# Will this change to a Trainium2 kernel pass its check?

The kernel runs 3 model parts in a row (stable3, qwenmoe, mobilellm) on the 8 cores of one Trainium2 chip. It is written with Tile and Bass and kept as a source tree under src/, which a build step joins into one file. The check builds it, runs it in the instruction-level simulator with the race detector on, and compares the outputs with a reference. The source before the change passes.

## The change

~~~diff
--- a/src/mobilellm/config.py
+++ b/src/mobilellm/config.py
@@ -31,7 +31,8 @@
     out = []
     for name in ("gate", "up"):
         src = ins[f"mobilellm_w_{name}"].rearrange("(k p) n -> p k n", p=128)
-        out.append(Load(f"mo_{name}", [128, TILES, 384], lambda t, src=src: [(t[:], src)]))
+        w3 = ins[f"mobilellm_w_{name}"].rearrange("(r f) n -> r f n", f=144)[:, 128:144]
+        out.append(Load(f"mo_{name}", [128, TILES, 384], lambda t, src=src, w3=w3: [(t[:, 0:8], src[:, 0:8]), (t[:, 8, :], w3)]))
     wd = ins["mobilellm_w_down"].rearrange("(k p) n -> p k n", p=128)
     return out + [Load("mo_down", [128, HID, D], lambda t: [(t[:], wd)])]
 
~~~

## Review

The change splits the gate and up weight loads in src/mobilellm/config.py: k-tiles 0 to 7 keep the old source view, and k-tile 8 is now read through a new view with f=144. This read is to show how TILES, HID and D are defined around the changed lines.

~~~text
$ cat -n src/mobilellm/config.py | sed -n '1,60p'
1	from src.common.stream import Load
2	D, MINE = 1152, 144
3	SEQ, GROUPS, HEADS, E = 6, 6, 3, 64
4	PAIRS = SEQ * GROUPS // 2
5	PITCH = 134
6	KEYS = 193
7	NEW = 96
8	TILES = 9
9	HID = 3
10	ROWS_MINE = [(0, 128), (128, 16)]
11	PROJECT = (0, 1, 2, 3, 4)
12	XT, SQ = 7, 6
13	KEY_FLIP = (5, 6)
14	def loads_project(ins):
15	    def pieces(t):
16	        out = []
17	        for i, (first, rows) in enumerate(ROWS_MINE):
18	            at = 0
19	            for name, width in (("q", D), ("k", 384), ("v", 384)):
20	                out.append((t[:rows, i, at:at + width], ins[f"mobilellm_w_{name}"][first:first + rows, :]))
21	                at += width
22	        return out
23	    return [Load("mo_qkv", [128, 2, 1920], pieces)]
24	def loads_past(ins, name):
25	    src = ins[f"mobilellm_{name}_past"].rearrange("b g (p h) e -> p (b g) (h e)", h=2)
26	    return [Load(f"mo_{name}", [96, 36, 128], lambda t: [(t[:], src)])]
27	def loads_out(ins):
28	    src = ins["mobilellm_w_o"].rearrange("(k p) n -> p k n", p=128)
29	    return [Load(f"mo_o{m}", [128, 3, D], lambda t, m=m: [(t[:], src[:, 3 * m:3 * m + 3])]) for m in range(3)]
30	def loads_mlp(ins):
31	    out = []
32	    for name in ("gate", "up"):
33	        src = ins[f"mobilellm_w_{name}"].rearrange("(k p) n -> p k n", p=128)
34	        out.append(Load(f"mo_{name}", [128, TILES, 384], lambda t, src=src: [(t[:], src)]))
35	    wd = ins["mobilellm_w_down"].rearrange("(k p) n -> p k n", p=128)
36	    return out + [Load("mo_down", [128, HID, D], lambda t: [(t[:], wd)])]
~~~

Lines 2 and 8 give D=1152, MINE=144 and TILES=9, so the new view has 8 groups of 144 rows and takes rows 128 to 143 of each. The question is which lines use mo_gate, mo_up, loads_mlp, the w_gate and w_up inputs, TILES or MINE.

~~~text
$ grep -rnE 'mo_gate|mo_up|mo_\{|loads_mlp|w_gate|w_up|\bTILES\b|\bMINE\b|ROWS_MINE|mobilellm_w_' src
src/qwenmoe/experts.py:31:    freed.wait(nc.scalar, kit.stream.count_of(f"qw_gate{e}1"))
src/qwenmoe/experts.py:38:    freed.wait(nc.vector, kit.stream.count_of(f"qw_up{e}1"))
src/qwenmoe/config.py:5:TILES = 16
src/qwenmoe/layer.py:20:        kit.stream.name_tensors(sec, "qw_gate00", upto)
src/stable3/config.py:4:TILES = CHUNKS * J
src/stable3/gate_up.py:2:from src.stable3.config import CHUNKS, GATE, HID, J, TILES, UP
src/stable3/gate_up.py:21:                                      start=k == 0 and m % 4 == 0, stop=k == TILES - 1, skip_group_check=True)
src/mobilellm/config.py:2:D, MINE = 1152, 144
src/mobilellm/config.py:8:TILES = 9
src/mobilellm/config.py:10:ROWS_MINE = [(0, 128), (128, 16)]
src/mobilellm/config.py:17:        for i, (first, rows) in enumerate(ROWS_MINE):
src/mobilellm/config.py:20:                out.append((t[:rows, i, at:at + width], ins[f"mobilellm_w_{name}"][first:first + rows, :]))
src/mobilellm/config.py:26:    return [Load(f"mo_{name}", [96, 36, 128], lambda t: [(t[:], src)])]
src/mobilellm/config.py:28:    src = ins["mobilellm_w_o"].rearrange("(k p) n -> p k n", p=128)
src/mobilellm/config.py:30:def loads_mlp(ins):
src/mobilellm/config.py:33:        src = ins[f"mobilellm_w_{name}"].rearrange("(k p) n -> p k n", p=128)
src/mobilellm/config.py:34:        out.append(Load(f"mo_{name}", [128, TILES, 384], lambda t, src=src: [(t[:], src)]))
src/mobilellm/config.py:35:    wd = ins["mobilellm_w_down"].rearrange("(k p) n -> p k n", p=128)
src/mobilellm/mlp.py:3:from src.mobilellm.config import HID, SEQ, TILES
src/mobilellm/mlp.py:12:            w = stream.wait(nc.tensor, f"mo_{name}")
src/mobilellm/mlp.py:14:                for k in range(TILES):
src/mobilellm/mlp.py:16:                                          start=k == 0, stop=k == TILES - 1)
src/mobilellm/mlp.py:17:            stream.free(mm, f"mo_{name}")
src/mobilellm/mlp.py:18:        freed.wait(nc.scalar, stream.count_of("mo_gate"))
src/mobilellm/mlp.py:21:        freed.wait(nc.vector, stream.count_of("mo_up"))
src/mobilellm/mlp.py:25:        for k in range(TILES):
src/mobilellm/mlp.py:36:        rest = TILES - SPLIT
src/mobilellm/mlp.py:43:        stream.name_tensors(sec, "mo_gate", "mo_down")
src/mobilellm/project.py:3:from src.mobilellm.config import MINE, PROJECT, ROWS_MINE, SQ, XT
src/mobilellm/project.py:9:        for i, (first, rows) in enumerate(ROWS_MINE):
src/mobilellm/project.py:16:        for i, (first, rows) in enumerate(ROWS_MINE):
src/mobilellm/project.py:19:        for i, (first, rows) in enumerate(ROWS_MINE):
src/mobilellm/project.py:22:        for i, (first, rows) in enumerate(ROWS_MINE):
src/mobilellm/project.py:29:            for i, (first, rows) in enumerate(ROWS_MINE):
src/mobilellm/project.py:38:        for i, (first, rows) in enumerate(ROWS_MINE):
src/mobilellm/out.py:3:from src.mobilellm.config import D, SEQ, TILES
src/mobilellm/out.py:14:                for k in range(TILES):
src/mobilellm/out.py:15:                    mm = nc.tensor.matmul(ps[:, k:54:TILES], lhsT=w[:, h, 128 * k:128 * k + 128], rhs=mem["mt"][:, 3 * m + h, :],
src/mobilellm/out.py:24:                                         in1=mem["gm"][:].rearrange("p (o k) -> p o k", o=1).broadcast_to([128, SEQ, TILES]), op=ALU.mult)
src/mobilellm/out.py:35:                                               in1=mem["r4"][:].rearrange("p (t o) -> p t o", o=1).broadcast_to([128, SEQ, TILES]), op=ALU.mult))
(55 lines in all)
~~~

The list names src/mobilellm/mlp.py line 12 as a wait on the gate and up loads and lines 14 and 16 as parts of the k loop. This read is to show which activation columns each weight k-tile multiplies, and how the file counts and frees the loads.

~~~text
$ cat -n src/mobilellm/mlp.py | sed -n '1,60p'
1	from src.common.kit import ACT, ALU
2	from src.common.lines import section
3	from src.mobilellm.config import HID, SEQ, TILES
4	GATE, UP, DOWN = 0, 1, (2, 4)
5	SPLIT = 5
6	def run(kit):
7	    nc, mem, stream = kit.nc, kit.mem, kit.stream
8	    pe, act, dve, freed = (kit.lines[n] for n in ("pe", "act", "dve", "freed"))
9	    h = mem["h4_all"][:].rearrange("p r (k t) -> p k r t", t=SEQ)
10	    with section(kit, "mo_mlp") as sec:
11	        for name, b in (("gate", GATE), ("up", UP)):
12	            w = stream.wait(nc.tensor, f"mo_{name}")
13	            for m in range(HID):
14	                for k in range(TILES):
15	                    mm = nc.tensor.matmul(mem.bank[b][:, 48 * m:48 * m + 48], lhsT=w[:, k, 128 * m:128 * m + 128], rhs=h[:, k],
16	                                          start=k == 0, stop=k == TILES - 1)
17	            stream.free(mm, f"mo_{name}")
18	        freed.wait(nc.scalar, stream.count_of("mo_gate"))
19	        silu = act.inc(nc.scalar.activation(out=mem["silu4"][:], in_=mem.bank[GATE][:, 0:144], func=ACT.Silu))
20	        act.wait(nc.vector, silu)
21	        freed.wait(nc.vector, stream.count_of("mo_up"))
22	        hid = dve.inc(nc.vector.tensor_tensor(out=mem["hid4"][:].rearrange("p m t -> p (m t)"), in0=mem["silu4"][:], in1=mem.bank[UP][:, 0:144], op=ALU.mult))
23	        w = stream.wait(nc.tensor, "mo_down")
24	        dve.wait(nc.tensor, hid)
25	        for k in range(TILES):
26	            b, at = (DOWN[0], 48 * k) if k < SPLIT else (DOWN[1], 48 * (k - SPLIT))
27	            for m in range(HID):
28	                mm = nc.tensor.matmul(mem.bank[b][:, at:at + 48], lhsT=w[:, m, 128 * k:128 * k + 128], rhs=mem["hid4"][:, m, :], start=m == 0, stop=m == HID - 1)
29	            if k == SPLIT - 1:
30	                first = pe.inc(mm)
31	        stream.free(mm, "mo_down")
32	        part = mem["part4"][:].rearrange("p (s t k) -> p k s t", s=8, t=SEQ)
33	        pe.wait(nc.vector, first)
34	        a = dve.inc(nc.vector.tensor_copy(out=part[:, 0:SPLIT], in_=mem.bank[DOWN[0]][:, 0:48 * SPLIT].rearrange("p (k s t) -> p k s t", k=SPLIT, s=8)))
35	        freed.wait(nc.scalar, stream.count_of("mo_down"))
36	        rest = TILES - SPLIT
37	        c = act.inc(nc.scalar.copy(out=part[:, SPLIT:], in_=mem.bank[DOWN[1]][:, 0:48 * rest].rearrange("p (k s t) -> p k s t", k=rest, s=8)))
38	        for line, count in ((dve, a), (act, c)):
39	            for name in ("h4_all", "silu4", "hid4", "part4"):
40	                sec.ends(line, count, mem[name])
41	            for b in (GATE, UP, *DOWN):
42	                sec.ends(line, count, mem.bank[b])
43	        stream.name_tensors(sec, "mo_gate", "mo_down")
~~~

The grep also named src/mobilellm/out.py lines 14, 15, 24 and 35, where TILES bounds the k loop, strides the columns at line 15 and is a broadcast width. This read is to show which row of the hidden state each partition and k column of the MLP activation holds.

~~~text
$ cat -n src/mobilellm/out.py | sed -n '1,50p'
1	from src.common.kit import ALU, AX
2	from src.common.lines import section
3	from src.mobilellm.config import D, SEQ, TILES
4	OUT, SUM = 3, 6
5	def run(kit):
6	    nc, mem, stream = kit.nc, kit.mem, kit.stream
7	    pe, dve, pool, freed = (kit.lines[n] for n in ("pe", "dve", "pool", "freed"))
8	    x2, st = mem["x2"], mem["stat"]
9	    with section(kit, "mo_out") as sec:
10	        ps = mem.bank[OUT]
11	        for m in range(3):
12	            w = stream.wait(nc.tensor, f"mo_o{m}")
13	            for h in range(3):
14	                for k in range(TILES):
15	                    mm = nc.tensor.matmul(ps[:, k:54:TILES], lhsT=w[:, h, 128 * k:128 * k + 128], rhs=mem["mt"][:, 3 * m + h, :],
16	                                          start=m == h == k == 0, stop=m == h == 2, skip_group_check=True)
17	            stream.free(mm, f"mo_o{m}")
18	        freed.wait(nc.vector, stream.count_of("mo_o2"))
19	        added = dve.inc(nc.vector.tensor_tensor(out=x2[:], in0=ps[:, 0:54], in1=mem["xt_own"][:], op=ALU.add))
20	        dve.wait(nc.vector, added)
21	        dve.wait(nc.vector, dve.inc(nc.vector.tensor_tensor(out=mem["sq4"][:], in0=x2[:], in1=x2[:], op=ALU.mult)))
22	        summed = dve.inc(nc.vector.tensor_reduce(out=st[:, 50:56], in_=mem["sq4"][:].rearrange("p (t k) -> p t k", t=SEQ), axis=AX.X, op=ALU.add))
23	        gained = nc.vector.tensor_tensor(out=mem["xg4"][:].rearrange("p (t k) -> p t k", t=SEQ), in0=x2[:].rearrange("p (t k) -> p t k", t=SEQ),
24	                                         in1=mem["gm"][:].rearrange("p (o k) -> p o k", o=1).broadcast_to([128, SEQ, TILES]), op=ALU.mult)
25	        gained = dve.inc(gained)
26	        dve.wait(nc.tensor, summed)
27	        total = pe.inc(nc.tensor.matmul(mem.bank[SUM][:, 0:6], lhsT=kit.c32["ones"], rhs=st[:, 50:56], start=True, stop=True))
28	        pe.wait(nc.vector, total)
29	        var = dve.inc(nc.vector.tensor_scalar(out=st[:, 56:62], in0=mem.bank[SUM][:, 0:6], scalar1=1.0 / D, scalar2=1e-6, op0=ALU.mult, op1=ALU.add))
30	        dve.wait(nc.gpsimd, var)
31	        rstd = pool.inc(nc.gpsimd.tensor_tensor(out=mem["r4"][:], in0=st[:, 56:62], in1=mem["minus_half"][:, 0:6], op=ALU.pow))
32	        pool.wait(nc.vector, rstd)
33	        dve.wait(nc.vector, gained)
34	        done = dve.inc(nc.vector.tensor_tensor(out=mem["h4"][:].rearrange("p (k t) -> p t k", t=SEQ), in0=mem["xg4"][:].rearrange("p (t k) -> p t k", t=SEQ),
35	                                               in1=mem["r4"][:].rearrange("p (t o) -> p t o", o=1).broadcast_to([128, SEQ, TILES]), op=ALU.mult))
36	        for name in ("mt", "x2", "xt_own", "sq4", "stat", "xg4", "gm", "r4", "h4", "minus_half", "tab32"):
37	            sec.ends(dve, done, mem[name])
38	        for b in (OUT, SUM):
39	            sec.ends(dve, done, mem.bank[b])
40	        stream.name_tensors(sec, "mo_o0", "mo_o2")
~~~

src/mobilellm/out.py lines 15 and 34 place row 128*k+p at partition p, column k; mlp.py lines 9 to 16 pair that column with weight tile k. New hazards: k-tile 8 holds other rows, shapes differ, or two pieces change a semaphore count or queue. src/mobilellm/config.py line 1 imports Load from src/common/stream.py. This read is to show how a Load with two pieces is issued: which queues, how many semaphore increments each piece brings, and what count the waits use.

~~~text
$ cat -n src/common/stream.py | sed -n '1,80p'
1	from dataclasses import dataclass, field
2	from src.common.arena import RING, size_of
3	from src.common.kit import BF16
4	from src.common.lines import Line
5	SEMS = 16
6	@dataclass
7	class Load:
8	    name: str
9	    shape: list
10	    pieces: object
11	    tensor: object = None
12	    ready: int = 0
13	    line: object = None
14	    after: int = -1
15	    dmas: list = field(default_factory=list)
16	class Stream:
17	    def __init__(self, kit, loads):
18	        self.kit, self.loads, self.issued, self.released = kit, loads, 0, 0
19	        self.by_name = {ld.name: ld for ld in loads}
20	        self.lines = [Line(kit.tc, f"load{i}") for i in range(SEMS)]
21	        for line in self.lines:
22	            kit.lines[line.name] = line
23	        self.freed = kit.lines["freed"] = Line(kit.tc, "freed")
24	        self.plan()
25	    def plan(self):
26	        at, spans, counts = 0, [], [0] * SEMS
27	        for i, ld in enumerate(self.loads):
28	            n = size_of(ld.shape, BF16)
29	            if at + n > RING:
30	                at = 0
31	            ld.tensor = self.kit.mem.put(f"w{i}", ld.shape, BF16, self.kit.mem.ring_at + at)
32	            over = [k for k, (a, b) in enumerate(spans) if a < at + n and at < b]
33	            ld.after = max([i - SEMS] + over)
34	            spans.append((at, at + n))
35	            at += n
36	            ld.line, ld.dmas = self.lines[i % SEMS], ld.pieces(ld.tensor)
37	            counts[i % SEMS] += 16 * len(ld.dmas)
38	            ld.ready = counts[i % SEMS]
39	        for i in range(1, len(self.loads)):
40	            self.loads[i].after = max(self.loads[i].after, self.loads[i - 1].after)
41	    def issue(self, upto, hold=None):
42	        sync = self.kit.nc.sync
43	        if hold:
44	            hold[0].wait(sync, hold[1])
45	        last = self.loads.index(self.by_name[upto])
46	        while self.issued <= last:
47	            ld = self.loads[self.issued]
48	            if ld.after >= 0:
49	                self.freed.wait(sync, ld.after + 1)
50	            for dst, src in ld.dmas:
51	                count = ld.line.inc(sync.dma_start(out=dst, in_=src), 16)
52	            assert count == ld.ready
53	            self.issued += 1
54	    def wait(self, engine, name):
55	        ld = self.by_name[name]
56	        ld.line.wait(engine, ld.ready)
57	        return ld.tensor
58	    def free(self, inst, name):
59	        assert self.loads[self.released].name == name, (name, self.loads[self.released].name)
60	        self.released += 1
61	        self.freed.inc(inst)
62	    def count_of(self, name):
63	        return self.loads.index(self.by_name[name]) + 1
64	    def name_tensors(self, sec, first, last):
65	        a, b = (self.loads.index(self.by_name[n]) for n in (first, last))
66	        for i in range(a, b + 1):
67	            ld = self.loads[i]
68	            if i < self.released:
69	                sec.ends(self.freed, i + 1, ld.tensor)
70	            elif i < self.issued:
71	                sec.ends(ld.line, ld.ready, ld.tensor)
~~~

src/common/stream.py lines 36 to 38 and 50 to 52 count 16 per piece and lines 54 to 57 wait for the total, so both pieces are counted. Still open: the destination has shape 128 by 384 and the source 8 by 16 by 384. The reading of mlp.py and out.py gives row 128*k+p only if the inputs keep natural row order. This grep is to show what reference.py says about the mobilellm gate, up and output weights, including any reordering of rows.

~~~text
$ grep -rnE mobilellm reference.py
8:kernel_name = 'stack_stable3_qwenmoe_mobilellm'
24:    return {'stable3_x': _draw(ks[0], (96, 2560), 1.0, 0.0), 'stable3_g_m': _draw(ks[1], (2560,), 0.1, 1.0), 'stable3_b_m': _draw(ks[2], (2560,), 0.1, 0.0), 'stable3_w_gate': _draw(ks[3], (2560, 6912), 0.019764, 0.0), 'stable3_w_up': _draw(ks[4], (2560, 6912), 0.019764, 0.0), 'stable3_w_down': _draw(ks[5], (6912, 25
33:def _turn_mobilellm(v, cos, sin):
56:def _mobilellm(x, g_a, w_q, w_k, w_v, k_past, v_past, w_o, g_m, w_gate, w_up, w_down, cos, sin):
62:    q = _turn_mobilellm(q, cos[:, None, None, :], sin[:, None, None, :])
63:    k = _turn_mobilellm(k, cos[:, None, :], sin[:, None, :])
76:def reference(stable3_x, stable3_g_m, stable3_b_m, stable3_w_gate, stable3_w_up, stable3_w_down, qwenmoe_g_m, qwenmoe_w_gate, qwenmoe_w_up, qwenmoe_w_down, qwenmoe_w_sg, qwenmoe_w_su, qwenmoe_w_sd, qwenmoe_gates, mobilellm_g_a, mobilellm_w_q, mobilellm_w_k, mobilellm_w_v, mobilellm_k_past, mobilellm_v_past, mobilell
79:    y2 = _mobilellm(y1[:48, :1152], mobilellm_g_a, mobilellm_w_q, mobilellm_w_k, mobilellm_w_v, mobilellm_k_past, mobilellm_v_past, mobilellm_w_o, mobilellm_g_m, mobilellm_w_gate, mobilellm_w_up, mobilellm_w_down, mobilellm_cos, mobilellm_sin)
~~~

The reference grep showed _mobilellm at line 56 and the inputs at line 24, without the sharding. This read is to show the row order of w_gate and w_up in reference.py.

~~~text
$ cat -n reference.py | sed -n '1,80p'
1	"""3 layers in a row; each one after the first takes a block of the output before it, and every output is returned.
2	1. The MLP half of one StableLM-3B-4E1T layer on 96 tokens.
3	2. The expert half of one Qwen1.5-MoE-style layer on 96 tokens.
4	3. One MobileLLM-600M layer, one new token for each of 48 sequences with a cache of 192.
5	"""
6	import jax
7	import jax.numpy as jnp
8	kernel_name = 'stack_stable3_qwenmoe_mobilellm'
9	
10	def _draw(key, shape, scale, shift):
11	    return (shift + scale * jax.random.normal(key, shape, jnp.float32)).astype(jnp.bfloat16)
12	
13	def _gates(key, tokens, experts, picks):
14	    logits = jax.random.normal(key, (tokens, experts), jnp.float32)
15	    cut = jnp.sort(logits, axis=-1)[:, experts - picks][:, None]
16	    return jax.nn.softmax(jnp.where(logits >= cut, logits, -jnp.inf), axis=-1)
17	
18	def _angles(first, count, width, base):
19	    steps = base ** (-jnp.arange(0, width, 2, dtype=jnp.float32) / width)
20	    return jnp.arange(first, first + count, dtype=jnp.float32)[:, None] * steps[None, :]
21	
22	def setup_inputs():
23	    ks = jax.random.split(jax.random.key(0), 29)
24	    return {'stable3_x': _draw(ks[0], (96, 2560), 1.0, 0.0), 'stable3_g_m': _draw(ks[1], (2560,), 0.1, 1.0), 'stable3_b_m': _draw(ks[2], (2560,), 0.1, 0.0), 'stable3_w_gate': _draw(ks[3], (2560, 6912), 0.019764, 0.0), 'stable3_w_up': _draw(ks[4], (2560, 6912), 0.019764, 0.0), 'stable3_w_down': _draw(ks[5], (6912, 2560), 0.012028, 0.0), 'qwenmoe_g_m': _draw(ks[8], (2048,), 0.1, 1.0), 'qwenmoe_w_gate': _draw(ks[9], (12, 2048, 704), 0.022097, 0.0), 'qwenmoe_w_up': _draw(ks[10], (12, 2048, 704), 0.022097, 0.0), 'qwenmoe_w_down': _draw(ks[11], (12, 704, 2048), 0.037689, 0.0), 'qwenmoe_w_sg': _draw(ks[12], (2048, 2816), 0.022097, 0.0), 'qwenmoe_w_su': _draw(ks[13], (2048, 2816), 0.022097, 0.0), 'qwenmoe_w_sd': _draw(ks[14], (2816, 2048), 0.018844, 0.0), 'qwenmoe_gates': _gates(ks[15], 96, 12, 4).astype(jnp.bfloat16), 'mobilellm_g_a': _draw(ks[17], (1152,), 0.1, 1.0), 'mobilellm_w_q': _draw(
25	
26	def _ln(v, gain, bias, eps):
27	    c = v - jnp.mean(v, axis=-1, keepdims=True)
28	    return c * jax.lax.rsqrt(jnp.mean(c * c, axis=-1, keepdims=True) + eps) * gain + bias
29	
30	def _rms(v, gain, eps):
31	    return v * jax.lax.rsqrt(jnp.mean(v * v, axis=-1, keepdims=True) + eps) * gain
32	
33	def _turn_mobilellm(v, cos, sin):
34	    n = cos.shape[-1]
35	    lo, hi, rest = (v[..., :n].copy(), v[..., n:2 * n].copy(), v[..., 2 * n:].copy())
36	    return jnp.concatenate([lo * cos - hi * sin, hi * cos + lo * sin, rest], axis=-1)
37	
38	def _stable3(x, g_m, b_m, w_gate, w_up, w_down):
39	    x, g_m, b_m, w_gate, w_up, w_down = (a.astype(jnp.float32) for a in (x, g_m, b_m, w_gate, w_up, w_down))
40	    h = _ln(x, g_m, b_m, 1e-06)
41	    hid = jax.nn.silu(h @ w_gate) * (h @ w_up)
42	    y = hid @ w_down
43	    x = x + y
44	    return x.astype(jnp.bfloat16)
45	
46	def _qwenmoe(x, g_m, w_gate, w_up, w_down, w_sg, w_su, w_sd, gates):
47	    x, g_m, w_gate, w_up, w_down, w_sg, w_su, w_sd, gates = (a.astype(jnp.float32) for a in (x, g_m, w_gate, w_up, w_down, w_sg, w_su, w_sd, gates))
48	    h = _rms(x, g_m, 1e-06)
49	    hid = jax.nn.silu(jnp.einsum('td,xdf->xtf', h, w_gate)) * jnp.einsum('td,xdf->xtf', h, w_up)
50	    y = jnp.einsum('tx,xtd->td', gates, jnp.einsum('xtf,xfd->xtd', hid, w_down))
51	    hid = jax.nn.silu(h @ w_sg) * (h @ w_su)
52	    y = y + hid @ w_sd
53	    x = x + y
54	    return x.astype(jnp.bfloat16)
55	
56	def _mobilellm(x, g_a, w_q, w_k, w_v, k_past, v_past, w_o, g_m, w_gate, w_up, w_down, cos, sin):
57	    x, g_a, w_q, w_k, w_v, k_past, v_past, w_o, g_m, w_gate, w_up, w_down, cos, sin = (a.astype(jnp.float32) for a in (x, g_a, w_q, w_k, w_v, k_past, v_past, w_o, g_m, w_gate, w_up, w_down, cos, sin))
58	    h = _rms(x, g_a, 1e-06)
59	    q = (h @ w_q).reshape(48, 6, 3, 64)
60	    k = (h @ w_k).reshape(48, 6, 64)
61	    val = (h @ w_v).reshape(48, 6, 64)
62	    q = _turn_mobilellm(q, cos[:, None, None, :], sin[:, None, None, :])
63	    k = _turn_mobilellm(k, cos[:, None, :], sin[:, None, :])
64	    keys = jnp.concatenate([k_past, k[:, :, None, :]], axis=2)
65	    vals = jnp.concatenate([v_past, val[:, :, None, :]], axis=2)
66	    s = jnp.einsum('bkge,bkse->bkgs', q, keys) * 0.125
67	    mix = jnp.einsum('bkgs,bkse->bkge', jax.nn.softmax(s, axis=-1), vals).reshape(48, 1152)
68	    y = mix @ w_o
69	    x = x + y
70	    h = _rms(x, g_m, 1e-06)
71	    hid = jax.nn.silu(h @ w_gate) * (h @ w_up)
72	    y = hid @ w_down
73	    x = x + y
74	    return x.astype(jnp.bfloat16)
75	
76	def reference(stable3_x, stable3_g_m, stable3_b_m, stable3_w_gate, stable3_w_up, stable3_w_down, qwenmoe_g_m, qwenmoe_w_gate, qwenmoe_w_up, qwenmoe_w_down, qwenmoe_w_sg, qwenmoe_w_su, qwenmoe_w_sd, qwenmoe_gates, mobilellm_g_a, mobilellm_w_q, mobilellm_w_k, mobilellm_w_v, mobilellm_k_past, mobilellm_v_past, mobilellm_w_o, mobilellm_g_m, mobilellm_w_gate, mobilellm_w_up, mobilellm_w_down, mobilellm_cos, mobilellm_sin):
77	    y0 = _stable3(stable3_x, stable3_g_m, stable3_b_m, stable3_w_gate, stable3_w_up, stable3_w_down)
78	    y1 = _qwenmoe(y0[:96, :2048], qwenmoe_g_m, qwenmoe_w_gate, qwenmoe_w_up, qwenmoe_w_down, qwenmoe_w_sg, qwenmoe_w_su, qwenmoe_w_sd, qwenmoe_gates)
79	    y2 = _mobilellm(y1[:48, :1152], mobilellm_g_a, mobilellm_w_q, mobilellm_w_k, mobilellm_w_v, mobilellm_k_past, mobilellm_v_past, mobilellm_w_o, mobilellm_g_m, mobilellm_w_gate, mobilellm_w_up, mobilellm_w_down, mobilellm_cos, mobilellm_sin)
80	    return (y0, y1, y2)
~~~

reference.py lines 71 to 72 contract natural rows without showing the sharding. One open hazard is that the exchange of h4_all changes the row order. This grep is to show where h4, h4_all, xt_own, x2 and gm are placed, written and read in src.

~~~text
$ grep -rnE '\"(h4|h4_all|xt_own|x2|gm|got_a)\"|def (slots_to_all|rows_to_owners)' src
src/mobilellm/mlp.py:9:    h = mem["h4_all"][:].rearrange("p r (k t) -> p k r t", t=SEQ)
src/mobilellm/mlp.py:39:            for name in ("h4_all", "silu4", "hid4", "part4"):
src/mobilellm/finish.py:10:        added = dve.inc(nc.vector.tensor_tensor(out=mem["y2t"][:], in0=mem.bank[SUM][:, 0:54], in1=mem["x2"][:], op=ALU.add))
src/mobilellm/finish.py:16:        for name in ("got4", "y2t", "x2", "y2", "tab16"):
src/mobilellm/out.py:8:    x2, st = mem["x2"], mem["stat"]
src/mobilellm/out.py:19:        added = dve.inc(nc.vector.tensor_tensor(out=x2[:], in0=ps[:, 0:54], in1=mem["xt_own"][:], op=ALU.add))
src/mobilellm/out.py:24:                                         in1=mem["gm"][:].rearrange("p (o k) -> p o k", o=1).broadcast_to([128, SEQ, TILES]), op=ALU.mult)
src/mobilellm/out.py:34:        done = dve.inc(nc.vector.tensor_tensor(out=mem["h4"][:].rearrange("p (k t) -> p t k", t=SEQ), in0=mem["xg4"][:].rearrange("p (t k) -> p t k", t=SEQ),
src/mobilellm/out.py:36:        for name in ("mt", "x2", "xt_own", "sq4", "stat", "xg4", "gm", "r4", "h4", "minus_half", "tab32"):
src/mobilellm/residual.py:13:        dst = mem["xt_own"][:].rearrange("p (t c j) -> p j c t", t=SEQ, c=3)
src/mobilellm/residual.py:17:        for name in ("y1a", "xt_own", "tab16"):
src/schedule.py:51:    with Exchange(kit, mem["got_a"]) as x:
src/schedule.py:52:        x.rows_to_owners(mem["got_a"], mem["part_a"])
src/schedule.py:53:    with Exchange(kit, mem["h4_all"]) as x:
src/schedule.py:59:        x.slots_to_all(mem["h4_all"], mem["h4"])
src/common/outputs.py:8:            mm = nc.tensor.matmul(ps[32 * c:32 * c + 32, 0:384], lhsT=kit.c16["fold12"][:96, :], rhs=mem["got_a"][:, 384 * c:384 * c + 384],
src/common/outputs.py:12:        for name in ("got_a", "y1a", "tab16"):
src/common/arena.py:9:    "got_a": ([96, 1152], BF16), "got_o": ([96, 1408], BF16), "y1a": ([96, 384], BF16), "y1b": ([64, 448], BF16), "y0r": ([32, 512], BF16),
src/common/arena.py:11:    "gm": ([128, 9], F32), "qk": ([128, 384], BF16), "v_new": ([32, 384], BF16), "qt": ([128, 3, 4, 6], BF16),
src/common/arena.py:13:    "mt": ([128, 9, 6], BF16), "xt_own": ([128, 54], BF16), "x2": ([128, 54], F32), "sq4": ([128, 54], F32), "xg4": ([128, 54], F32),
src/common/arena.py:14:    "r4": ([128, 6], F32), "h4": ([128, 54], BF16), "h4_all": ([128, 8, 54], BF16), "silu4": ([128, 144], F32), "hid4": ([128, 3, 48], BF16),
src/common/vectors.py:47:        nc.vector.tensor_copy(out=mem["gm"][:], in_=bank[TURN][:, 66:75])
src/common/vectors.py:55:            for name in ("rows", "gates_in", "gain2", "turn", "turn_parts", "ga", "gm", "gates", "place", "place32", "tab16", "tab32"):
src/common/exchange.py:21:    def rows_to_owners(self, dst, src):
src/common/exchange.py:31:    def slots_to_all(self, dst, src):
~~~

The placement grep names src/mobilellm/residual.py line 13 as the writer view of xt_own with columns split t, c, j. This read is to show which feature index each partition and k column of xt_own takes.

~~~text
$ cat -n src/mobilellm/residual.py | sed -n '1,25p'
1	from src.common.kit import BF16
2	from src.common.lines import section
3	from src.mobilellm.config import SEQ
4	BANK = 5
5	def run(kit):
6	    nc, mem, pe, dve = kit.nc, kit.mem, kit.lines["pe"], kit.lines["dve"]
7	    with section(kit, "mo_residual") as sec:
8	        ps = mem.bank[BANK][:].bitcast(BF16)
9	        for j in range(3):
10	            op = nc.tensor.transpose(ps[:, 96 * j:96 * j + 96], mem["y1a"][:, 128 * j:128 * j + 128], kit.c16["ident"][:96, 0:96])
11	        pe.wait(nc.vector, pe.inc(op))
12	        src = ps[:, 0:288].rearrange("p (j c t) -> p j c t", j=3, c=3)
13	        dst = mem["xt_own"][:].rearrange("p (t c j) -> p j c t", t=SEQ, c=3)
14	        for j in range(3):
15	            done = nc.vector.tensor_copy(out=dst[:, j], in_=src[:, j, :, 0:SEQ])
16	        done = dve.inc(done)
17	        for name in ("y1a", "xt_own", "tab16"):
18	            sec.ends(dve, done, mem[name])
19	        sec.ends(dve, done, mem.bank[BANK])
~~~

residual.py lines 8 to 15 put feature 384*c+128*j+p at partition p, column 3c+j. The same grep names src/common/exchange.py line 31 as slots_to_all, which fills h4_all. This read is to show whether the exchange keeps the partition and k column of h4 or regroups them by 144 rows.

~~~text
$ cat -n src/common/exchange.py | sed -n '1,60p'
1	import concourse.bass as bass
2	from concourse.engine_type import EngineType
3	from concourse.replica_groups import get_cc_xor_peer_info
4	from src.common.kit import CORES, F32
5	ALL = [list(range(CORES))]
6	class Exchange:
7	    def __init__(self, kit, *tensors):
8	        self.kit, self.tensors = kit, tensors
9	        kit.exchanges = getattr(kit, "exchanges", 0) + 1
10	        self.opened = kit.tc.collective(replica_groups=ALL, shared_outs=[t[:] for t in tensors], sems=1, stream=f"x{kit.exchanges}")
11	    def __enter__(self):
12	        self.cc = self.opened.__enter__()
13	        (self.came,) = self.cc.sems
14	        return self
15	    def __exit__(self, *what):
16	        return self.opened.__exit__(*what)
17	    def broadcast(self, dst, src, **pattern):
18	        return self.cc.remote_dma_broadcast_einops(dst, src, remote_sem=self.came, **pattern)
19	    def expect(self, count):
20	        self.cc.wait_inc(self.came, count, acquire=[t[:] for t in self.tensors])
21	    def rows_to_owners(self, dst, src):
22	        n = 0
23	        for half in range(2):
24	            rows = slice(48 * half, 48 * half + 48)
25	            n += self.broadcast(dst[rows, :], src[rows, :], rearrange="R (S t) n -> S (R t) n", sizes={"t": 6})
26	        self.expect(n)
27	    def features_to_owners(self, dst, src, width):
28	        self.expect(self.broadcast(dst[:], src[0:48, :], rearrange="R q (S n) -> S q R n", sizes={"n": width}))
29	    def sequences_to_owners(self, dst, src):
30	        self.expect(self.broadcast(dst[:].bitcast(F32), src[:].bitcast(F32), rearrange="R (S t) n -> S (R t) n", sizes={"t": 6}))
31	    def slots_to_all(self, dst, src):
32	        flat = src[:] if len(src.shape) == 2 else src[:].rearrange("p k t -> p (k t)")
33	        self.expect(self.broadcast(dst[:], flat, repeat="R p f -> S p R f"))
34	    def slots_to_owners(self, dst, src):
35	        self.expect(self.broadcast(dst[:], src[:], rearrange="R p (S f) -> S p R f", sizes={"S": 8}))
36	    def to_rank0(self, pieces):
37	        for arm in self.kit.tc.SwitchCoreId([EngineType.Pool], n=128):
38	            rank = arm.logical % CORES
39	            peer = get_cc_xor_peer_info(arm.logical, rank, node_id_4=arm.node_id_4)
40	            to = {"rid": peer.peer_routing_id, "pnc": peer.peer_pid, "write_sem": self.came.sem}
41	            moves = [([bass.Src(src)], [bass.Dst(place(rank), **to)]) for place, src in pieces]
42	            self.cc.remote_dma_fused([bass.RemoteDMATransfer(pieces=moves, dma_engine_mask=peer.peer_dma_mask)])
43	            if rank == 0:
44	                come = [get_cc_xor_peer_info(arm.logical + r, r, node_id_4=arm.node_id_4).peer_dma_mask for r in range(CORES)]
45	                self.expect(sum(bin(m).count("1") for m in come))
46	def row_pieces(out, src, blocks, width, first=0):
47	    def place(half, n):
48	        return lambda r: out[48 * half + 6 * r:48 * half + 6 * r + 6, first + width * n:first + width * n + width]
49	    return [(place(half, n), src[32 * n + 6 * half:32 * n + 6 * half + 6, 0:width]) for n in range(blocks) for half in range(2)]
~~~

exchange.py line 33 keeps p and f. How each core gets its piece of the weights is still open. This grep is to show where src divides the inputs over the cores and whether any code permutes rows before the kernel.

~~~text
$ grep -rnE 'shard|split|PartitionSpec|permut|reshape|def kernel|n_cores|in_specs|take\(' src
src/main.py:2:from src.common.shards import SHARDS
src/main.py:3:def input_shard_spec():
src/build.py:31:            out |= {(a.asname or a.name).split(".")[0] for a in n.names}
src/build.py:50:            ours = isinstance(n, ast.ImportFrom) and (n.level or (n.module or "").split(".")[0] == "src")
src/build.py:51:            ours = ours or isinstance(n, ast.Import) and any(a.name.split(".")[0] == "src" for a in n.names)
src/build.py:101:                    short = (a.asname or a.name).split(".")[0]
src/build.py:111:            line = self.text.split("\n")[n.lineno - 1].encode()
src/build.py:146:        lines = [x.encode() for x in self.text.rstrip("\n").split("\n")]
~~~

The shard grep names src/common/shards.py through the import in src/main.py line 2. This grep is to show how the mobilellm weights are sharded.

~~~text
$ grep -rnE . src/common/shards.py
1:ALL8 = ("core_a", "core_b", "hbm")
2:PAIRS = ("core_a", "core_b")
3:HALF = "hbm"
4:SHARDS = {
5:    "stable3_w_gate": (None, ALL8),
6:    "stable3_w_up": (None, ALL8),
7:    "stable3_w_down": (ALL8, None),
8:    "qwenmoe_w_gate": (PAIRS, None, HALF),
9:    "qwenmoe_w_up": (PAIRS, None, HALF),
10:    "qwenmoe_w_down": (PAIRS, HALF, None),
11:    "qwenmoe_w_sg": (None, ALL8),
12:    "qwenmoe_w_su": (None, ALL8),
13:    "qwenmoe_w_sd": (ALL8, None),
14:    "qwenmoe_gates": (None, PAIRS),
15:    "mobilellm_g_a": (ALL8,),
16:    "mobilellm_w_q": (ALL8, None),
17:    "mobilellm_w_k": (ALL8, None),
18:    "mobilellm_w_v": (ALL8, None),
19:    "mobilellm_k_past": (ALL8, None, None, None),
20:    "mobilellm_v_past": (ALL8, None, None, None),
21:    "mobilellm_w_gate": (None, ALL8),
22:    "mobilellm_w_up": (None, ALL8),
23:    "mobilellm_w_down": (ALL8, None),
24:}
~~~

shards.py lines 21 and 22 split only the columns of w_gate and w_up, so rows keep natural order. The row order is settled on printed lines. The lines read do not show whether a plain DMA balances 128 partitions against 8 by 16 rows, so a refusal stays open. The question is whether the run gives wrong values or the build refuses the second piece.

## Verdict

1. The change splits mo_gate and mo_up in two. Tiles 0 to 7 keep rows 0 to 1023; partition 16r+f of tile 8 now takes row 144r+128+f, formerly row 1024+16r+f.
2. Memory: stream.py lines 28 to 35 place by shape, which is unchanged, and take overlaps from it. Both pieces follow the wait of lines 48 and 49. Closed.
3. Counts: lines 37 and 38 add 16 per piece, so each load counts 32. Line 52 asserts the total, line 56 waits for it. Early increments of one piece cannot reach it; line 33 makes a load wait for the release of the load 16 earlier on its semaphore. Closed.
4. Row order: shards.py lines 21 and 22 split columns only. residual.py lines 12 to 15 and out.py lines 15 and 34 put feature 128k+p at partition p, column k; exchange.py line 33 keeps that. mlp.py lines 14 to 16 multiply column k by weight tile k. Column 8 therefore needs rows 1024+p.
5. 144r+128+f equals 1024+16r+f at r=7 alone, so 112 of 128 partitions of tile 8 hold other rows, in gate and up. reference.py line 71 contracts natural rows. This fires.
6. Open: the DMA pairs [128, 384] with [8, 16, 384]. The lines read do not decide whether Bass refuses this. Wrong values in the third output weigh most.

Forecast: wrong values.

## The check

~~~text
tile_stack_stable3_qwenmoe_mobilellm.py: 30 modules, 1286 lines
Relative error of output 0 in the simulator: 3.066e-03
Relative error of output 1 in the simulator: 4.716e-03
Relative error of output 2 in the simulator: 2.366e-01
E   AssertionError: relative error 2.366233e-01 > 2e-2 in output 2
E   assert 0.23662326975934006 < 0.02
1 failed
~~~

## Finding the cause

The run gave a relative error of 2.366e-01 in output 2 against a limit of 2e-2, while outputs 0 and 1 stayed at 3.066e-03 and 4.716e-03; Bass accepted the second piece. The patch points that piece at rows 1024 to 1151 and keeps the two loads. The question is whether output 2 comes back under the limit.

The message names output 2, the third layer's result, with relative error 2.366e-01 above 2e-2. The line of the change that defines w3 in src/mobilellm/config.py takes rows 144r+128 to 144r+143 of each of 8 groups, so partition 16r+f of weight tile 8 holds row 144r+128+f. src/mobilellm/mlp.py lines 14 to 16 multiply that tile by column 8 of h4_all, which by residual.py lines 12 to 15 and out.py lines 15 and 34 holds feature 1024+p at partition p. The rows agree at r=7 alone, so 112 of 128 partitions carry products of mismatched rows, in gate and in up. Tiles 0 to 7 are paired correctly. The second piece must read rows 1024 to 1151.

~~~diff
--- a/src/mobilellm/config.py
+++ b/src/mobilellm/config.py
@@ -31,7 +31,7 @@
     out = []
     for name in ("gate", "up"):
         src = ins[f"mobilellm_w_{name}"].rearrange("(k p) n -> p k n", p=128)
-        w3 = ins[f"mobilellm_w_{name}"].rearrange("(r f) n -> r f n", f=144)[:, 128:144]
+        w3 = ins[f"mobilellm_w_{name}"][1024:1152, :]
         out.append(Load(f"mo_{name}", [128, TILES, 384], lambda t, src=src, w3=w3: [(t[:, 0:8], src[:, 0:8]), (t[:, 8, :], w3)]))
     wd = ins["mobilellm_w_down"].rearrange("(k p) n -> p k n", p=128)
     return out + [Load("mo_down", [128, HID, D], lambda t: [(t[:], wd)])]
~~~

The check should pass. Output 2 should fall from 2.366e-01 to under 2e-2, likely to a few thousandths, and outputs 0 and 1 should keep 3.066e-03 and 4.716e-03, because the patch alters the source rows of one piece in each of the gate and up loads.

~~~text
tile_stack_stable3_qwenmoe_mobilellm.py: 30 modules, 1286 lines
Relative error of output 0 in the simulator: 3.066e-03
Relative error of output 1 in the simulator: 4.716e-03
Relative error of output 2 in the simulator: 6.282e-03
1 passed
~~~

## Why

In src/mobilellm/config.py the change filled tile 8 of mo_gate and mo_up through w3, which put row 144r+128+f on partition 16r+f. src/mobilellm/mlp.py lines 14 to 16 multiply that tile by column 8 of h4_all, which holds feature 1024+p at partition p. The two orders agree at r=7 alone, so 112 of 128 partitions met the wrong row. The changed kernel failed with relative error 2.366e-01 in output 2; with w3 set to rows 1024 to 1151 and both pieces kept, it passed at 6.282e-03. The runs changed gate and up together and do not separate their shares. In these runs the check passed where each partition of a gate or up weight tile carried the row of the feature it met in h4_all, and failed where 112 partitions of tile 8 did not.

Read before the verdict: src/mobilellm/config.py:1-60, src/mobilellm/mlp.py:1-60, src/mobilellm/out.py:1-50, src/common/stream.py:1-80, reference.py:1-80, src/mobilellm/residual.py:1-25, src/common/exchange.py:1-60.
